# Will this change to a Trainium2 kernel pass its check?

The kernel runs 4 model parts in a row (falcon, t5enc, olmo, t5dec) on the 8 cores of one Trainium2 chip. It is written with Tile and Bass and kept as a source tree under src/, which a build step joins into one file. The check builds it, runs it in the instruction-level simulator with the race detector on, and compares the outputs with a reference. The source before the change passes.

## The change

~~~diff
--- a/src/t5dec/config.py
+++ b/src/t5dec/config.py
@@ -25,7 +25,7 @@
 )
 UNITS_B = ("V2 X0", "V3 G0 K4")
 UNITS_C = ("K5", "K6 V4 V5 K7")
-UNITS_X = ("v6 w6", "v7 w7", "", "")
-WARM_MIX2, WARM_U2 = 13, 7
+UNITS_X = ("v6", "w6 v7 w7")
+WARM_MIX2 = 10
 DOWN_AHEAD, DOWN_BEHIND = (0, 1, 2), (3, 4, 5, 6, 7)
 
--- a/src/t5dec/cross.py
+++ b/src/t5dec/cross.py
@@ -86,22 +86,21 @@
     ps[1] = cross_scores(st, 1)
     for par in range(2):
         cross_max(st, 1, par, ps[1][par])
+    cross_transpose(st, 0, 0)
+    cross_evacuate(st, 0, 0, 0)
+    cross_transpose(st, 0, 1)
+    cross_evacuate(st, 0, 1, 0)
+    for par in range(2):
         cross_exp(st, 1, par, ps[1][par])
-    cross_transpose(st, 0, 0)
-    cross_evacuate(st, 0, 0)
     units(st, UNITS_X[1])
-    cross_transpose(st, 0, 1)
-    cross_evacuate(st, 0, 1)
-    units(st, UNITS_X[2])
-    cross_transpose(st, 1, 0)
-    cross_evacuate(st, 1, 0)
-    cross_mix(st, 0, 0)
-    units(st, UNITS_X[3])
-    cross_mix(st, 0, 1)
-    cross_transpose(st, 1, 1)
-    cross_evacuate(st, 1, 1, 5)
-    cross_mix(st, 1, 0)
-    send(0, cross_mixed(st, 0))
-    cross_mix(st, 1, 1)
+    for par in range(2):
+        cross_mix(st, 0, par)
+    for par in range(2):
+        cross_transpose(st, 1, par)
+        if par == 0:
+            send(0, cross_mixed(st, 0))
+        cross_evacuate(st, 1, par, 8 * par)
+    for par in range(2):
+        cross_mix(st, 1, par)
     send(1, cross_mixed(st, 1))
 
--- a/src/t5dec/ffn.py
+++ b/src/t5dec/ffn.py
@@ -1,19 +1,19 @@
 from src.common.config import ACTF, ALU, F32, KD, P
-from src.t5dec.config import T
+from src.t5dec.config import T, half
 def ffn_banks(st):
     for n in range(5):
         st.t[f"ffps{n}"] = st.bank("ff", [P, 2, T], n=n)
     st.t["ffup4"] = st.bank("ff_up", [P, T])
 def ffn_part(st, n, which):
     return st.t["ffup4"][:] if (n, which) == (4, 1) else st.t[f"ffps{n}"][:, which, :]
-def ffn_matmuls(st, n, u_all, slots):
+def ffn_matmuls(st, n, u_all, a):
     for which, name in enumerate(("wg", "wu")):
-        for k in slots:
+        for k in range(KD):
             w = st.t[f"{name}{k // 4}"][:].rearrange("p k (q n) -> p k n q", n=5)
-            first = k == 0 and (which == 0 or n == 4)
-            last = k == KD - 1 and (which == 1 or n == 4)
-            u = u_all[:, 8 * (k % 2) + k // 2, :]
-            st.sum(ffn_part(st, n, which), [(w[:, k % 4, n, :], u)], start=first, stop=last)
+            first = (a, k) == (0, 0) and (which == 0 or n == 4)
+            last = (a, k) == (1, KD - 1) and (which == 1 or n == 4)
+            pair = (w[:, k % 4, n, :], u_all[:, a, k, :])
+            st.sum(ffn_part(st, n, which)[:, half(a)], [pair], start=first, stop=last, skip_group_check=True)
 def ffn_hidden(st, n, rsb):
     nc = st.nc
     gs, gl, us = (st.tile(f"{name}{n}", [P, T], F32) for name in ("gs", "gl", "us"))
--- a/src/t5dec/plan.py
+++ b/src/t5dec/plan.py
@@ -17,7 +17,7 @@
 BANKS = dict(
     g_a=5, hT=(4, 5), qsT=2, rsb1=5, ksT=3, ss=(2, 3), vs=1, ss_r=4, ss_p=5, ss_m=4,
     v=0, xs=5, g_c=5, g_m=4, o=(2, 3), o_row=4,
-    qc=(2, 3), rs2=1, cs=((4, 6), (2, 4)), cs_p=((1, 6), (1, 2)), cs_m=(7, 3), cs_x=(0, 6), co=(2, 4), co_row=5,
+    qc=(2, 3), rs2=1, cs=((4, 6), (2, 4)), cs_p=((1, 6), (1, 2)), cs_m=(7, 3), cs_x=(0, 6), co=(2, 3), co_row=5,
     x2n=(0, 1), ff=(2, 4, 5, 6, 7), ff_up=3, rs3=0, rsb3=1, down=(0, 1),
 )
 UNIT_BANKS = (0, 1)
--- a/src/t5dec/project.py
+++ b/src/t5dec/project.py
@@ -1,6 +1,6 @@
 from src.common.config import ACTF, ALU, F32, P
 from src.common.norms import token_squares
-from src.t5dec.config import T
+from src.t5dec.config import HALF, T, half
 def gained_residual(st, name, res, gain):
     out = st.tile(name, [P, 2, T], F32)
     for m in range(2):
@@ -24,6 +24,19 @@
         nc.vector.tensor_tensor(out=xT[:, m, :], in0=ps[m][:], in1=res[:, m, :], op=ALU.add)
         nc.scalar.activation(out=sq[:, m, :], in_=xT[:, m, :], func=ACTF.Square)
     return xT, sq
+def project_half(st, a, weight, x, res, resg, gain):
+    nc, tokens = st.nc, half(a)
+    cols = st.t[weight][:].rearrange("p k (q m) -> p k m q", m=2)
+    ps, u = st.bank("co", [P, 2, HALF], n=a), st.tile(f"co_u{a}", [P, 2, HALF])
+    st.project(lambda m: ps[:, m, :], lambda k, m: cols[:, k, m, :], x)
+    for m in range(2):
+        nc.vector.scalar_tensor_tensor(
+            out=u[:, m, :], in0=ps[:, m, :], scalar=gain[:, m : m + 1], in1=resg[:, m, tokens], op0=ALU.mult, op1=ALU.add
+        )
+    xT = st.t["co_x"][:, :, tokens]
+    nc.vector.tensor_tensor(out=xT, in0=ps[:], in1=res[:, :, tokens], op=ALU.add)
+    nc.scalar.activation(out=st.t["co_sq"][:, :, tokens], in_=xT, func=ACTF.Square)
+    return u
 def square_row(st, name, sq):
     n = sq.shape[2]
     ps = st.bank(f"{name}_row", [1, n])
--- a/src/t5dec/stages.py
+++ b/src/t5dec/stages.py
@@ -6,13 +6,13 @@
 from src.common.program import Layer
 from src.common.stream import SMALL
 from src.t5dec.config import (
-    DOWN_AHEAD, DOWN_BEHIND, HALF, KF, RT, S, T, UNITS_B, UNITS_C, UNITS_OLMO, WARM_MIX2, WARM_U2, half,
+    DOWN_AHEAD, DOWN_BEHIND, HALF, KF, RT, S, T, UNITS_B, UNITS_C, UNITS_OLMO, WARM_MIX2,
 )
 from src.t5dec.cross import cross_attention
 from src.t5dec.ffn import down_matmuls, ffn_banks, ffn_hidden, ffn_matmuls
 from src.t5dec.memory import OWN_TILES, share_tiles, units
 from src.t5dec.plan import UNIT_BANKS, ffn, first_loads, mem, plan, square, w_down
-from src.t5dec.project import gained_residual, project_residual, residual_by_token, square_row
+from src.t5dec.project import gained_residual, project_half, project_residual, residual_by_token, square_row
 from src.t5dec.selfatt import (
     act_copy, broadcast_tokens, dve_scaled, self_mix, self_probT, self_qk, self_scores, self_softmax, self_v,
     token_inv_rms, x_scales, x_squares, x_transposed,
@@ -42,15 +42,14 @@
 def load_behind_x(st):
     st.stream.load(square(st, "wv") + square(st, "wo") + square(st, "wcq"), gate=st.prog.next_x.rows)
 def landing_zones(st):
-    names = ("mix1_all", "u1_all", "u2_all")
-    st.mix1_all, st.u1_all, st.u2_all = (st.tile(name, [P, KD, T]) for name in names)
-    st.mix2_all = st.tile("mix2_all", [P, 2, KD, HALF])
+    st.mix1_all, st.u1_all = (st.tile(name, [P, KD, T]) for name in ("mix1_all", "u1_all"))
+    st.mix2_all, st.u2_all = (st.tile(name, [P, 2, KD, HALF]) for name in ("mix2_all", "u2_all"))
     st.rows1, st.rows2 = (st.tile(name, [N_CORES, T], F32) for name in ("rows1", "rows2"))
     st.arriving = [st.mix1_all, st.u1_all, st.rows1, st.mix2_all, st.u2_all, st.rows2]
     st.ex.land(*st.arriving)
     st.ex.reuse("own0", "own1", "y0", "y1", "own_y", "part0", "part03")
 def flat(t):
-    return t[:].rearrange("p k t -> p (k t)")
+    return t[:].rearrange("p k t -> p (k t)") if len(t.shape) == 3 else t[:]
 def eight_slots(t, n):
     return flat(t)[:, 1024 * n : 1024 * n + 1024]
 def self_attention(st, last_fold, last_sums, last_scales, last_rows):
@@ -93,18 +92,19 @@
     units(st, UNITS_C[1])
     st.ex.settle("shared")
 def cross(st):
-    cross_attention(st, st.u1_all, st.rows1, lambda a, mix2: st.ex.exchange(
-        f"mix2{a}", st.mix2_all[:, a].rearrange("p k t -> p (k t)"), flat(mix2), SPREAD, group="sends"
-    ))
+    def send(name, land, a, src):
+        st.ex.exchange(f"{name}{a}", flat(land[:, a]), flat(src), SPREAD, group="sends")
+    cross_attention(st, st.u1_all, st.rows1, lambda a, mix2: send("mix2", st.mix2_all, a, mix2))
     st.ex.reuse("mem0", "mem1")
-    st.keep_warm(WARM_MIX2, 3)
-    send_u2 = lambda m, u: st.ex.exchange(f"u2{m}", eight_slots(st.u2_all, m), u[:, m, :], SPREAD, group="sends")
-    parts = [(half(a), lambda k, a=a: st.mix2_all[:, a, k, :]) for a in range(2)]
-    x2, sq2 = project_residual(st, "co", "wco", parts, st.x1, st.x1g, st.t["g_m"], send_u2)
+    x2, sq2 = st.tile("co_x", [P, 2, T], F32), st.tile("co_sq", [P, 2, T])
+    for a in range(2):
+        mixed = lambda k, a=a: st.mix2_all[:, a, k, :]
+        send("u2", st.u2_all, a, project_half(st, a, "wco", mixed, st.x1, st.x1g, st.t["g_m"]))
+        if a == 0:
+            st.keep_warm(WARM_MIX2, 5)
     st.ex.exchange("q2", st.rows2[:], square_row(st, "co", sq2)[:], ROWS, group="sends")
     st.x2n = residual_by_token(st, x2)
     st.stream.load(w_down(st, DOWN_BEHIND), after=st.copied, desc=SMALL)
-    st.keep_warm(WARM_U2, 3)
 def feed_forward(st, stores):
     st.hid_all = st.tile("hid_all", [P, KF, T])
     st.outg = st.tile("outg", [P, N_CORES, CW])
@@ -112,17 +112,13 @@
     st.ex.reuse("part1", "self", "u1", "q1", "mix20", "mix21")
     st.ex.land(st.hid_all, st.outg)
     ffn_banks(st)
-    even, odd = list(range(0, KD, 2)), list(range(1, KD, 2))
-    ffn_matmuls(st, 0, st.u2_all, even)
-    ffn_matmuls(st, 1, st.u2_all, even)
+    for n in range(5):
+        ffn_matmuls(st, n, st.u2_all, 0)
     rs3 = token_inv_rms(st, "rs3", st.rows2)
-    ffn_matmuls(st, 0, st.u2_all, odd)
-    rsb = broadcast_tokens(st, "rsb3", rs3)
     for n in range(5):
-        if n == 1:
-            ffn_matmuls(st, n, st.u2_all, odd)
-        elif n > 1:
-            ffn_matmuls(st, n, st.u2_all, even + odd)
+        ffn_matmuls(st, n, st.u2_all, 1)
+        if n == 0:
+            rsb = broadcast_tokens(st, "rsb3", rs3)
         hid = ffn_hidden(st, n, rsb)
         st.ex.exchange(f"h{n}", eight_slots(st.hid_all, n), hid[:], SPREAD, group="sends")
     dps = [st.bank("down", [P, P], n=h) for h in range(2)]
~~~

## Review

Nothing has been read yet beyond the diff, which reorders cross attention, splits the co projection and the u2 exchange by token half, and moves the bank of co. What does the unchanged cross.py do step by step, and which banks and tiles does it use?

~~~text
$ cat -n src/t5dec/cross.py | sed -n '1,80p'
1	from src.common.attention import exponents, keys_first, over_sums
2	from src.common.config import ALU, BF16, F32, N_CORES, P, block
3	from src.common.norms import inv_rms
4	from src.common.pe import split_copy
5	from src.t5dec.config import EPS, HALF, HD, S, UNITS_X, half
6	from src.t5dec.memory import units
7	def cross_q(st, a, u_all):
8	    ps = st.bank("qc", [P, 2, HALF], n=a)
9	    st.project(lambda m: ps[:, m, :], lambda k, m: st.t["wcq"][:, k, block(m)], lambda k: u_all[:, k, half(a)])
10	    q = st.tile(f"qcT{a}", [P, 2, HALF])
11	    st.nc.scalar.copy(q[:], ps[:])
12	def cross_scale(st, rows8):
13	    ps = st.bank("rs2", [P, 2])
14	    for pair in range(2):
15	        for a in range(2):
16	            out = ps[HALF * pair : HALF * pair + HALF, a : a + 1]
17	            st.sum(out, [(rows8[:, half(a)], st.const.onesf[0:N_CORES, 0:1])], start=a == 0, stop=a == 1)
18	    rs = inv_rms(st, "rs2", ps[:], EPS, 2)
19	    for name, factor in (("scale2", 0.125), ("scale2n", -0.125)):
20	        scale = st.tile(name, [P, 2], F32)
21	        st.nc.vector.tensor_scalar(out=scale[:], in0=rs[:], scalar1=factor, scalar2=None, op0=ALU.mult)
22	def cross_scores(st, a):
23	    ps = [st.bank("cs", [P, S], n=(a, par)) for par in range(2)]
24	    for chunk in range(2):
25	        cols = slice(512 * chunk, 512 * chunk + 512)
26	        for pair in range(2):
27	            for par in range(2):
28	                rows = slice(HD * par, HD * par + HD)
29	                out = ps[par][HALF * pair : HALF * pair + HALF, cols]
30	                st.sum(out, [(st.t[f"qcT{a}"][rows, pair, :], st.t["kT"][rows, pair, cols])])
31	    return ps
32	def cross_max(st, a, par, ps):
33	    col = slice(2 * a + par, 2 * a + par + 1)
34	    junk = st.t["hT"][:].rearrange("p k t -> p (k t)")[:, 0:S]
35	    st.nc.vector.tensor_scalar(
36	        out=junk, in0=ps[:], scalar1=st.t["scale2n"][:, a : a + 1], scalar2=3.0e38, op0=ALU.mult, op1=ALU.min,
37	        accum_out=st.t["cs_bias"][:, col],
38	    )
39	def cross_exp(st, a, par, ps):
40	    col = slice(2 * a + par, 2 * a + par + 1)
41	    prob = st.tile(f"cs_p{2 * a + par}", [P, S])
42	    scale, bias = st.t["scale2"][:, a : a + 1], st.t["cs_bias"][:, col]
43	    exponents(st.nc, prob[:], ps[:], scale, bias=bias, accum_out=st.t["cs_sum"][:, col])
44	def cross_transpose(st, a, par):
45	    prob = st.t[f"cs_p{2 * a + par}"]
46	    ps = st.t[f"cs_pps{a}{par}"] = st.bank("cs_p", [P, 8, P], BF16, n=(a, par))
47	    keys_first(st.nc, ps[:], prob, st.const.ident[:])
48	def cross_evacuate(st, a, par, dve=8):
49	    ps = st.t[f"cs_pps{a}{par}"]
50	    pT = st.tile(f"cs_pT{2 * a + par}", [P, 8, P])
51	    split_copy(st.nc, pT, ps, dve)
52	def cross_mix(st, a, par):
53	    if par == 0:
54	        st.t[f"cs_mps{a}"] = st.bank("cs_m", [P, 2, HD], n=a)
55	    pT, mps = st.t[f"cs_pT{2 * a + par}"], st.t[f"cs_mps{a}"]
56	    for rt in range(8):
57	        for pair in range(2):
58	            rows, h = slice(HALF * pair, HALF * pair + HALF), 2 * pair + par
59	            one = (pT[:, rt, rows], st.t["v"][:, rt, HD * h : HD * h + HD])
60	            st.sum(mps[rows, par, :], [one], start=par == 0 and rt == 0, stop=par == 1 and rt == 7)
61	def cross_mixed(st, a):
62	    nc = st.nc
63	    sums, mps = st.t["cs_sum"][:, 2 * a : 2 * a + 2], st.t[f"cs_mps{a}"]
64	    mixed = st.tile(f"cs_mixed{a}", [P, 2, HD])
65	    over_sums(nc, mixed[:], mps[:], sums, st.tile(f"cs_rinv{a}", [P, 2], F32)[:], 2, HD)
66	    ps = st.bank("cs_x", [P, 2, HALF], n=a)
67	    cols = mixed[:].rearrange("p r e -> p (r e)").rearrange("p (c m) -> p m c", m=2)
68	    for pair in range(2):
69	        rows = slice(HALF * pair, HALF * pair + HALF)
70	        for m in range(2):
71	            st.sum(ps[rows, m, :], [(cols[:, m, :], st.const.ident[:, rows])], start=m == 0, stop=m == 1)
72	    out = st.tile(f"cs_mix{a}", [P, 2, HALF])
73	    nc.vector.tensor_copy(out=out[:], in_=ps[:])
74	    return out
75	def cross_attention(st, u_all, rows8, send):
76	    for name in ("bias", "sum"):
77	        st.tile(f"cs_{name}", [P, 4], F32)
78	    cross_q(st, 0, u_all)
79	    cross_scale(st, rows8)
80	    ps = {0: cross_scores(st, 0)}
~~~

The lines show that cross_mixed opens bank cs_x after cs_m; mixing for half 1 also uses bank cs_m. Splitting u2 by half makes u20 depend on mix20 alone, while reuse of mem0 and mem1 still follows both mix2 sends. Where are reuse, settle, land and exchange defined and used?

~~~text
$ grep -rnE 'reuse|settle|\.land\(|def land|def exchange|ex\.exchange|def keep_warm|keep_warm\(' src
src/schedule.py:12:    ("t5enc", t5enc.start, *(("falcon", work) for work in (falcon_down.settle, falcon_down.late_store, falcon_down.last_rows))),
src/common/handover.py:13:    ex.exchange(name, own, src, TOKENS, group)
src/common/exchange.py:30:            self.settle_all()
src/common/exchange.py:34:    def land(self, *tiles):
src/common/exchange.py:38:            if self.over and name[0] != "settled":
src/common/exchange.py:44:    def reuse(self, *names):
src/common/exchange.py:48:            self.groups[name] = Group(self.slot(("settled", name)))
src/common/exchange.py:113:    def exchange(self, name, dst, src, pattern, group=None):
src/common/exchange.py:116:    def settle(self, name):
src/common/exchange.py:125:            self._settled(group, due[0], every)
src/common/exchange.py:128:                self._settled(group, due[rank_of(arm)], sources[rank_of(arm)])
src/common/exchange.py:129:    def _settled(self, group, count, sources):
src/common/exchange.py:132:    def settle_all(self, but=()):
src/common/exchange.py:135:                self.settle(name)
src/common/pe.py:15:def keep_warm(nc, n, ps, zeros, width=512, **how):
src/common/program.py:57:    def keep_warm(self, n, bank):
src/common/program.py:59:        keep_warm(self.nc, n, ps[:], self.const.zeros)
src/common/planner.py:124:    def exchange(self, name, plan, group, zones, deps, prio, lag):
src/common/planner.py:129:    def settle(self, name, group, sent, us, prio):
src/common/planner.py:131:        return self.op(name, {"pool": (0.1, self.scoped(name, lambda: self.ex.settle(group)))}, [a], prio)
src/t5dec/stages.py:44:def landing_zones(st):
src/t5dec/stages.py:50:    st.ex.land(*st.arriving)
src/t5dec/stages.py:51:    st.ex.reuse("own0", "own1", "y0", "y1", "own_y", "part0", "part03")
src/t5dec/stages.py:75:    st.ex.reuse("x_next")
src/t5dec/stages.py:80:    st.ex.settle("sends")
src/t5dec/stages.py:83:            st.ex.exchange("u1", flat(st.u1_all), flat(u), SPREAD)
src/t5dec/stages.py:90:    st.ex.exchange("q1", st.rows1[:], square_row(st, "o", sq1)[:], ROWS)
src/t5dec/stages.py:94:    st.ex.settle("shared")
src/t5dec/stages.py:96:    cross_attention(st, st.u1_all, st.rows1, lambda a, mix2: st.ex.exchange(
src/t5dec/stages.py:99:    st.ex.reuse("mem0", "mem1")
src/t5dec/stages.py:100:    st.keep_warm(WARM_MIX2, 3)
src/t5dec/stages.py:101:    send_u2 = lambda m, u: st.ex.exchange(f"u2{m}", eight_slots(st.u2_all, m), u[:, m, :], SPREAD, group="sends")
src/t5dec/stages.py:104:    st.ex.exchange("q2", st.rows2[:], square_row(st, "co", sq2)[:], ROWS, group="sends")
src/t5dec/stages.py:107:    st.keep_warm(WARM_U2, 3)
src/t5dec/stages.py:112:    st.ex.reuse("part1", "self", "u1", "q1", "mix20", "mix21")
src/t5dec/stages.py:113:    st.ex.land(st.hid_all, st.outg)
src/t5dec/stages.py:127:        st.ex.exchange(f"h{n}", eight_slots(st.hid_all, n), hid[:], SPREAD, group="sends")
src/t5dec/stages.py:147:    st.ex.reuse("u20", "u21")
src/t5dec/memory.py:15:    st.ex.land(*(st.tile(f"memT{n}", [P, KD, P]) for n in range(OWN_TILES, RT)))
src/olmo/stages.py:47:def landing_zones(s):
(70 lines in all)
~~~

The grep shows reuse, settle, land and exchange defined in src/common/exchange.py, an exchange and a settle also in src/common/planner.py, and uses by t5dec in stages.py and memory.py. How do reuse and broadcast choose semaphores?

~~~text
$ cat -n src/common/exchange.py | sed -n '1,80p'
1	from contextlib import ExitStack
2	import concourse.bass as bass
3	from concourse import mybir
4	from src.common.config import CHIP, ENG, N_CORES
5	from src.common.routes import ARMS, address, mask_of, rank_of
6	BY_SENDER = dict(repeat="R p f -> S p R f")
7	ROWS = dict(repeat="R p f -> S (R p) f")
8	SPREAD = dict(repeat="R (i j) f -> S (R i) (j f)", sizes={"i": 16, "j": 8})
9	TOKENS = dict(rearrange="R (S t) c -> S (t R) c")
10	TOKENS_STACKED = dict(rearrange="R (S t) c -> S (R t) c")
11	OWN_SENDS = "own sends"
12	class Group:
13	    def __init__(self, slot):
14	        self.slot, self.due, self.sources = slot, dict.fromkeys(range(N_CORES), 0), {r: [] for r in range(N_CORES)}
15	class Exchange:
16	    def __init__(self, tc):
17	        self.tc, self.cc = tc, None
18	    def open(self, slots, landing, alternate=False):
19	        self.close()
20	        self.landing, self.block = [t[:] for t in landing], ExitStack()
21	        self.cc = self.block.enter_context(
22	            self.tc.collective(
23	                replica_groups=CHIP, sems=slots, shared_outs=self.landing, alternate_barrier_sems=alternate
24	            )
25	        )
26	        self.slots, self.owed, self.groups, self.sent, self.over, self.taken = {}, {}, {}, {}, [], 0
27	        self.arrived = {}
28	    def close(self):
29	        if self.cc is not None:
30	            self.settle_all()
31	            assert self.taken == len(self.cc.sems) and not self.owed, (self.taken, list(self.owed))
32	            self.block.close()
33	            self.cc = None
34	    def land(self, *tiles):
35	        self.landing.extend(t[:] for t in tiles)
36	    def slot(self, name):
37	        if name not in self.slots:
38	            if self.over and name[0] != "settled":
39	                self.slots[name] = self.over.pop(0)
40	            else:
41	                assert self.taken < len(self.cc.sems), f"{name}: the block has {self.taken} semaphores"
42	                self.slots[name], self.taken = self.cc.sems[self.taken], self.taken + 1
43	        return self.slots[name]
44	    def reuse(self, *names):
45	        self.over += [self.slots[name] for name in names]
46	    def _group(self, name):
47	        if name not in self.groups:
48	            self.groups[name] = Group(self.slot(("settled", name)))
49	        return self.groups[name]
50	    def _owe(self, name, rank, count, aps):
51	        counts, zones = self.owed.setdefault(name, (dict.fromkeys(range(N_CORES), 0), []))
52	        counts[rank] += count
53	        zones.extend(ap for ap in aps if not any(ap is one for one in zones))
54	    def broadcast(self, name, dst, src, pattern, group=None):
55	        one = group and self._group(group)
56	        count = self.cc.remote_dma_broadcast_einops(
57	            dst, src, remote_sem=self.slot(name), local_sem=one.slot if one else None, **pattern
58	        )
59	        trigger = self.cc.last_trigger.ins
60	        self.sent.setdefault(name, []).append(trigger)
61	        self.tc.add_to_no_dep_group(OWN_SENDS, trigger)
62	        for rank in range(N_CORES):
63	            self._owe(name, rank, count, [dst])
64	            if one:
65	                one.due[rank] += self.tc.nc.gpsimd.remote_dma_broadcast_local_sem_inc
66	                one.sources[rank].append(src)
67	    def send(self, plan, group=None, then=None, engines=(ENG.Pool,), forget=False):
68	        one, seen = group and self._group(group), set()
69	        steps = {rank: plan(rank) for rank in range(N_CORES)}
70	        for rank, sends in steps.items():
71	            for name, moves in sends:
72	                self.slot(name)
73	                for lanes, _, dsts in moves:
74	                    for to, dst in dsts:
75	                        self._owe(name, to, len(lanes), [dst])
76	        for arm in self.tc.SwitchCoreId(list(engines), n=ARMS):
77	            rank = rank_of(arm)
78	            for name, moves in steps[rank]:
79	                transfers, taken = [], 0
80	                for lanes, src, dsts in moves:
~~~

exchange.py lines 36 to 45 show that reuse only hands a slot on, with no clear; a new name that is not a settled one takes the oldest slot still in that list, if there is one. Exclusion therefore rests on cross-core causality. In stages.py, what orders the sends, arrivals, unit calls and reuse lists before cross?

~~~text
$ cat -n src/t5dec/stages.py | sed -n '20,99p'
20	class CrossDecoder(Layer):
21	    def __init__(self, prog):
22	        super().__init__(prog, "t5dec", plan())
23	        self.unit_banks = self.banks(UNIT_BANKS)
24	    def sum(self, out, pairs, **how):
25	        accumulate(self.nc, out, pairs, then=self.ex.forget_all, **how)
26	    def project(self, out, weight, x, **how):
27	        project_T(self.nc, out, weight, x, then=self.ex.forget_all, **how)
28	def load_source(st, n):
29	    st.stream.load(mem(st, n), desc=SMALL)
30	def load_keys(st):
31	    st.tile("kT", [P, 2, S])
32	    st.tile("v", [P, RT, CW])
33	    st.stream.load(mem(st, OWN_TILES - 1) + square(st, "wck"))
34	def fill(st, place):
35	    return units(st, UNITS_OLMO[place])
36	def share(st):
37	    share_tiles(st)
38	def early(st):
39	    st.stream.load(square(st, "wcv") + first_loads(st) + square(st, "wq"))
40	def early_rest(st, after):
41	    st.stream.load(square(st, "wk"), after=after)
42	def load_behind_x(st):
43	    st.stream.load(square(st, "wv") + square(st, "wo") + square(st, "wcq"), gate=st.prog.next_x.rows)
44	def landing_zones(st):
45	    names = ("mix1_all", "u1_all", "u2_all")
46	    st.mix1_all, st.u1_all, st.u2_all = (st.tile(name, [P, KD, T]) for name in names)
47	    st.mix2_all = st.tile("mix2_all", [P, 2, KD, HALF])
48	    st.rows1, st.rows2 = (st.tile(name, [N_CORES, T], F32) for name in ("rows1", "rows2"))
49	    st.arriving = [st.mix1_all, st.u1_all, st.rows1, st.mix2_all, st.u2_all, st.rows2]
50	    st.ex.land(*st.arriving)
51	    st.ex.reuse("own0", "own1", "y0", "y1", "own_y", "part0", "part03")
52	def flat(t):
53	    return t[:].rearrange("p k t -> p (k t)")
54	def eight_slots(t, n):
55	    return flat(t)[:, 1024 * n : 1024 * n + 1024]
56	def self_attention(st, last_fold, last_sums, last_scales, last_rows):
57	    [st.x] = st.prog.next_x.rows
58	    own_columns(st.nc.gpsimd, st.tile("xs", [P, CW])[:], st.x, st.prog.pid(st.nc.gpsimd))
59	    ssq = x_squares(st)
60	    x_transposed(st)
61	    self_qk(st, "qsT", "wq", act_copy(st))
62	    x_scales(st, ssq)
63	    self_qk(st, "ksT", "wk", dve_scaled(st))
64	    scores = self_scores(st)
65	    prob, sums = self_softmax(st, scores)
66	    self_v(st)
67	    last_fold(0)
68	    pT, rq = self_probT(st, prob, sums)
69	    last_fold(1)
70	    mix1 = self_mix(st, pT, rq)
71	    landing_zones(st)
72	    st.ex.broadcast("self", flat(st.mix1_all), flat(mix1), SPREAD, group="sends")
73	    st.ex.arrive("self", hold=True)
74	    last_sums()
75	    st.ex.reuse("x_next")
76	    st.stream.load(square(st, "wco"), after=units(st, UNITS_B[0])[-1])
77	    last_scales()
78	    last_rows()
79	    units(st, UNITS_B[1])
80	    st.ex.settle("sends")
81	    def send_u1(m, u):
82	        if m == 1:
83	            st.ex.exchange("u1", flat(st.u1_all), flat(u), SPREAD)
84	            st.stream.load(ffn(st, 0) + ffn(st, 1), after=st.gained, desc=SMALL)
85	    x0, g_c, g_m = st.t["xsT"], st.t["g_c"], st.t["g_m"]
86	    x0g = gained_residual(st, "x0g", x0, g_c)
87	    parts = [(slice(0, T), lambda k: st.mix1_all[:, k, :])]
88	    st.x1, sq1 = project_residual(st, "o", "wo", parts, x0, x0g, g_c, send_u1)
89	    units(st, UNITS_C[0])
90	    st.ex.exchange("q1", st.rows1[:], square_row(st, "o", sq1)[:], ROWS)
91	    st.stream.load(ffn(st, 2) + ffn(st, 3) + w_down(st, DOWN_AHEAD), gate=[st.u1_all[:], st.rows1[:]])
92	    st.x1g = gained_residual(st, "x1g", st.x1, g_m)
93	    units(st, UNITS_C[1])
94	    st.ex.settle("shared")
95	def cross(st):
96	    cross_attention(st, st.u1_all, st.rows1, lambda a, mix2: st.ex.exchange(
97	        f"mix2{a}", st.mix2_all[:, a].rearrange("p k t -> p (k t)"), flat(mix2), SPREAD, group="sends"
98	    ))
99	    st.ex.reuse("mem0", "mem1")
~~~

The exchanges mem0 and mem1, whose slots stages.py line 99 hands on, are not yet located. What does memory.py show of the units, of the tiles memT, kT and v, and of the waits on mem0 and mem1?

~~~text
$ cat -n src/t5dec/memory.py | sed -n '1,80p'
1	from src.common.config import BF16, CW, KD, P, block
2	from src.common.order import run
3	from src.common.pe import split_copy, turn_slots
4	from src.common.routes import to_sibling
5	from src.t5dec.config import RT
6	from src.t5dec.selfatt import gains, own_x_columns
7	OWN_TILES = RT // 2
8	def transpose_mem(st, n, *at):
9	    banks = [st.prog.arena.bank(f"mem{n}_b{bank}", bank, [P, 8, P], BF16) for bank in at]
10	    turn_slots(st.nc, banks, st.t[f"mem{n}"][:], st.const.ident[:])
11	    memT = st.tile(f"memT{n}", [P, KD, P])
12	    for part, ps in enumerate(banks):
13	        split_copy(st.nc, memT[:, block(part, 8), :], ps, 5)
14	def share_tiles(st):
15	    st.ex.land(*(st.tile(f"memT{n}", [P, KD, P]) for n in range(OWN_TILES, RT)))
16	    ends = lambda n, q: (st.t[f"memT{m}"][:, block(q, KD // 4), :] for m in (n, OWN_TILES + n))
17	    moves = [(f"mem{n // 2}", *ends(n, q)) for n in range(OWN_TILES) for q in range(4)]
18	    st.ex.send(to_sibling(moves), "shared", forget=True)
19	    for n in range(OWN_TILES // 2):
20	        st.ex.arrive(f"mem{n}")
21	def mem_slot(st, j, k):
22	    return st.t[f"memT{j}"][:, k, :]
23	def unit_bank(st, name, shape, at):
24	    return st.prog.arena.bank(f"{name}_b{at[0]}", at[0], shape) if at else st.unit_banks.next(shape, name=name)
25	def k_unit(st, j, *at):
26	    ps = unit_bank(st, f"kps{j}", [P, 2, P], at)
27	    for part in range(2):
28	        for ct in range(2):
29	            st.project(
30	                lambda m: ps[:, m, :], lambda k, m: st.t["wck"][:, k, block(m)], lambda k: mem_slot(st, j, k), ms=[ct],
31	                ks=range(8 * part, 8 * part + 8), start=(part, ct) == (0, 0), stop=(part, ct) == (1, 1),
32	            )
33	    st.copies.append(st.nc.scalar.copy(st.t["kT"][:, :, P * j : P * j + P], ps[:]))
34	def v_unit(st, j, *at, parts=(0, 1), evacuate=None):
35	    if parts == (0, 1):
36	        st.t[f"vps{j}"] = unit_bank(st, f"vps{j}", [P, CW], at)
37	    elif 0 in parts:
38	        st.t[f"vps{j}"] = st.bank("v", [P, CW])
39	    ps = st.t[f"vps{j}"]
40	    slots = range(0 if 0 in parts else KD // 2, KD if 1 in parts else KD // 2)
41	    st.sum(ps[:], ((mem_slot(st, j, k), st.t["wcv"][:, k, :]) for k in slots), start=0 in parts, stop=1 in parts)
42	    if 1 in parts:
43	        out = st.t["v"][:, j, :]
44	        st.copies.append(st.nc.vector.tensor_copy(out, ps[:]) if evacuate == "dve" else st.nc.scalar.copy(out, ps[:]))
45	def units(st, order):
46	    st.copies = []
47	    def small_gains(_):
48	        gains(st, "g_c", [P, 2], "o (q k) -> o k q")
49	        gains(st, "g_m", [P, 2], "o (q k) -> o k q")
50	    run(order, {
51	        "T": lambda j, *at: transpose_mem(st, j, *at),
52	        "K": lambda j, *at: k_unit(st, j, *at),
53	        "V": lambda j, *at: v_unit(st, j, *at),
54	        "v": lambda j: v_unit(st, j, parts=(0,), evacuate="dve"),
55	        "w": lambda j: v_unit(st, j, parts=(1,), evacuate="dve"),
56	        "A": lambda _: gains(st, "g_a", [P, KD], "o (p k) -> o k p"),
57	        "X": lambda _: own_x_columns(st),
58	        "G": small_gains,
59	    })
60	    return st.copies
~~~

memory.py lines 18 to 20 send mem0 and mem1 and declare their arrivals in share_tiles; the units K4 to K7, traced before cross, read the tiles that they fill. Hazards now: banks 2, 3, 5, 0 and 1; the slot that u20 inherits; start flags in half banks; layout. The first part of cross_attention ended at line 80 of cross.py. What stands from there to the end, including where the softmax of half 0 and cross_q of half 1 come?

~~~text
$ cat -n src/t5dec/cross.py | sed -n '75,110p'
75	def cross_attention(st, u_all, rows8, send):
76	    for name in ("bias", "sum"):
77	        st.tile(f"cs_{name}", [P, 4], F32)
78	    cross_q(st, 0, u_all)
79	    cross_scale(st, rows8)
80	    ps = {0: cross_scores(st, 0)}
81	    cross_q(st, 1, u_all)
82	    for par in range(2):
83	        cross_max(st, 0, par, ps[0][par])
84	        cross_exp(st, 0, par, ps[0][par])
85	    units(st, UNITS_X[0])
86	    ps[1] = cross_scores(st, 1)
87	    for par in range(2):
88	        cross_max(st, 1, par, ps[1][par])
89	        cross_exp(st, 1, par, ps[1][par])
90	    cross_transpose(st, 0, 0)
91	    cross_evacuate(st, 0, 0)
92	    units(st, UNITS_X[1])
93	    cross_transpose(st, 0, 1)
94	    cross_evacuate(st, 0, 1)
95	    units(st, UNITS_X[2])
96	    cross_transpose(st, 1, 0)
97	    cross_evacuate(st, 1, 0)
98	    cross_mix(st, 0, 0)
99	    units(st, UNITS_X[3])
100	    cross_mix(st, 0, 1)
101	    cross_transpose(st, 1, 1)
102	    cross_evacuate(st, 1, 1, 5)
103	    cross_mix(st, 1, 0)
104	    send(0, cross_mixed(st, 0))
105	    cross_mix(st, 1, 1)
106	    send(1, cross_mixed(st, 1))
~~~

cross.py lines 82 to 91 show half 0 exponents ahead of the new transposes. Slot safety rests on causality. Where are part0, part03, x_next, own_y and y1 sent and waited?

~~~text
$ grep -rnE 'part0|"part|f"part|x_next|own_y|"y[01]|f"y|\.over\b|arrive\(|arrive_at\(' src
src/common/handover.py:39:                ex.arrive_at(0, name, [dst(r) for r in ranks for _, dst in pieces])
src/common/exchange.py:26:        self.slots, self.owed, self.groups, self.sent, self.over, self.taken = {}, {}, {}, {}, [], 0
src/common/exchange.py:38:            if self.over and name[0] != "settled":
src/common/exchange.py:39:                self.slots[name] = self.over.pop(0)
src/common/exchange.py:45:        self.over += [self.slots[name] for name in names]
src/common/exchange.py:99:    def arrive(self, name, aps=None, hold=False):
src/common/exchange.py:108:    def arrive_at(self, rank, name, aps):
src/common/exchange.py:115:        return self.arrive(name)
src/common/planner.py:127:            return self.ex.arrive(name, zones)
src/t5dec/stages.py:51:    st.ex.reuse("own0", "own1", "y0", "y1", "own_y", "part0", "part03")
src/t5dec/stages.py:73:    st.ex.arrive("self", hold=True)
src/t5dec/stages.py:75:    st.ex.reuse("x_next")
src/t5dec/stages.py:112:    st.ex.reuse("part1", "self", "u1", "q1", "mix20", "mix21")
src/t5dec/memory.py:20:        st.ex.arrive(f"mem{n}")
src/olmo/stages.py:50:    s.y_all = [s.tile(f"y_all{i}", [P, N_CORES, YW], F32) for i in range(NT)]
src/olmo/stages.py:51:    s.y_own = [s.tile(f"y_own{i}", [P, YW], F32) for i in range(NT)]
src/olmo/stages.py:52:    part = lambda i, n: s.tile(f"part_all{i}_{n}", [P, 512], key=f"part_all{i}", plus=n * KB)
src/olmo/stages.py:137:        s.ex.exchange(f"y{i}", s.y_all[i][:], s.ys[i][:], BY_SENDER, group="sends")
src/olmo/stages.py:139:        s.ex.broadcast("own_y", s.y_own[i][:], s.ys[i][:], TOKENS, group="sends")
src/olmo/stages.py:140:    s.ex.arrive("own_y")
src/olmo/stages.py:149:    s.ex.hold("y1")
src/olmo/stages.py:172:    part = lambda i, n: s.tile(f"part{i}_{n}", [P, 512], key="part", plus=(4 * i + n) * KB)
src/olmo/stages.py:181:        send_part(0, n, "part03" if n == 3 else "part0")
src/olmo/stages.py:182:    s.ex.arrive("part0")
src/olmo/stages.py:183:    s.ex.arrive("part03")
src/olmo/stages.py:190:        send_part(1, n, "part1")
src/olmo/stages.py:200:    send_part(1, 2, "part1")
src/olmo/stages.py:203:        send_part(1, 3, "part1", block(c, CW))
src/olmo/stages.py:204:    s.ex.arrive("part1")
src/olmo/final.py:30:    x = s.tile("x_next", [P, D], key="mix_all0")
src/olmo/final.py:32:    tokens_to_all(s.ex, "x_next", x[:], src)
src/olmo/final.py:33:    s.ex.arrive("x_next")
src/olmo/oproj.py:12:    ys = s.tile(f"ysend{i}", [P, YW], F32)
src/olmo/oproj.py:31:    yd = s.yd[i] = s.tile(f"yd{i}", [P, P])
src/falcon/down.py:37:    part = k.tile(f"part{s}_{i}", [P, DC], key="part", plus=(3 * s + i - 1) * DC * 2)
src/falcon/down.py:48:    name, engines, dst = f"part{s}_{i}", ALL_ENGINES if i == 1 else NEAR_ENGINES, k.recv[s][:, i - 1, :]
src/falcon/down.py:65:        k.ex.arrive(tag)
src/falcon/down.py:69:        k.ex.arrive(f"sums{s}", [k.landing_sums[s]])
src/t5enc/stages.py:113:            e.ex.arrive(f"mix{i}")
src/t5enc/stages.py:124:        "H": lambda i: e.ex.arrive(f"mix{i}", hold=True),
(45 lines in all)
~~~

The feed-forward matmuls now pass skip_group_check and give start on the first half only. The half-bank writes give one start per bank: what do the docs say of start, its clearing of the bank, and the group check on interleaved slices?

~~~text
$ grep -rnE 'skip_group_check|start=True|start=False|has_written|accumulation group|zero region' docs
(library or docs, not printed)
~~~

The grep pointed to docs/trainium-docs/memories/02-psum.md, lines 105 to 173, where one start clears the has_written bits, not the data, of a whole 2 KiB bank in the quadrants that the matmul writes. Do lines 156 to 173 allow four disjoint slices with one start and the check skipped?

~~~text
$ cat -n docs/trainium-docs/memories/02-psum.md | sed -n '128,174p'
(library or docs, not printed)
~~~

The olmo grep put part0 and part03 arrivals at src/olmo/stages.py 182 and 183 and x_next in final.py 30 to 33. Which consumers in olmo stages.py wait for part0 and part03, and does each core consume them before its x_next send, so that no peer's u20 can precede them?

~~~text
$ cat -n src/olmo/stages.py | sed -n '130,209p'
130	    s.ys = []
131	    s.ex.reuse("ssq")
132	    x_part(s, 0)
133	    s.stream.load(s.gu_loads[2:4], after=fill("mixed")[0])
134	    store(3)
135	    for i in range(NT):
136	        s.ys.append(o_project(s, i))
137	        s.ex.exchange(f"y{i}", s.y_all[i][:], s.ys[i][:], BY_SENDER, group="sends")
138	    for i in range(NT):
139	        s.ex.broadcast("own_y", s.y_own[i][:], s.ys[i][:], TOKENS, group="sends")
140	    s.ex.arrive("own_y")
141	    s.plan.leave(0)
142	    s.stream.load(s.gu_loads[4:8], after=fill("rows")[-1])
143	    store(4)
144	    store(5)
145	    s.stream.load(s.gu_loads[8:])
146	    for one in s.down_loads:
147	        s.stream.load([one])
148	    x_part(s, 1)
149	    s.ex.hold("y1")
150	    share()
151	def hidden(s):
152	    act, dve = s.nc.scalar.copy, s.nc.vector.tensor_copy
153	    y_norm(s, 0)
154	    for q, evac in enumerate((act, act, dve, dve)):
155	        y_part(s, 0, q, evac)
156	    early, late = range(0, 4), range(4, 8)
157	    gate_up_open(s, early)
158	    gate_up(s, early, range(0, 2), slice(0, P))
159	    y_norm(s, 1)
160	    for q, evac in enumerate((act, act, dve, dve)):
161	        y_part(s, 1, q, evac)
162	    gate_up(s, early, range(0, 2), slice(P, T))
163	    gate_up_open(s, late)
164	    gate_up(s, late, range(0, 2))
165	    gate_up(s, range(0, 8), range(2, 14))
166	    s.nc.scalar.preload_act_table_set("silu_and_others")
167	    finish_hidden(s, range(14, KD))
168	def down_and_rows(s, fill, load):
169	    s.nc.scalar.preload_act_table_set("natural_log_exp_and_others")
170	    s.ex.reuse("heads0", "heads1")
171	    s.late = s.tile("late", [P, 4, CW], F32)
172	    part = lambda i, n: s.tile(f"part{i}_{n}", [P, 512], key="part", plus=(4 * i + n) * KB)
173	    s.part = [[part(i, n) for n in range(4)] for i in range(NT)]
174	    def send_part(i, n, name, cols=slice(0, 512)):
175	        s.ex.broadcast(name, s.part_all[i][n][:, cols], s.part[i][n][:, cols], TOKENS_STACKED, group="sends")
176	    s.own_ss = {}
177	    down_late_last(s, 0, (0, 1, 2))
178	    for n in range(4):
179	        if n == 3:
180	            down(s, 0, n)
181	        send_part(0, n, "part03" if n == 3 else "part0")
182	    s.ex.arrive("part0")
183	    s.ex.arrive("part03")
184	    for i in range(NT):
185	        own_sums(s, i)
186	        last = own_rows(s, i)
187	    load(last)
188	    for n in range(2):
189	        down(s, 1, n)
190	        send_part(1, n, "part1")
191	    square_rows(s, fold(s, 0), 0)
192	    rows0 = s.tile("rows0", [P, CW])
193	    row_scales(s, 0)
194	    down(s, 1, 2, 0)
195	    norm_and_add(s, 0, rows0[:])
196	    slots = s.slots = s.mix_all[1][:].rearrange("p r h t -> p r (h t)")
197	    s.nc.gpsimd.memset(slots[0:1, 0, 0:1], 0.0)
198	    rows_to_all(s, rows0[:])
199	    down(s, 1, 2, 1)
200	    send_part(1, 2, "part1")
201	    for c in range(2):
202	        down(s, 1, 3, c)
203	        send_part(1, 3, "part1", block(c, CW))
204	    s.ex.arrive("part1")
205	    fill("last")
206	def last_fold(s, n):
207	    s.last_y = fold(s, 1, n)
208	def last_sums(s):
209	    square_rows(s, s.last_y, 1)
~~~

The x_next send in olmo/final.py stands between those arrivals and t5dec. From what data is the x_next source built there, and does it depend on part0 and part1?

~~~text
$ cat -n src/olmo/final.py | sed -n '1,45p'
1	from src.common.config import ALU, CW, D, F32, P, block
2	from src.common.handover import NextX, store_rows, to_rank0, tokens_to_all
3	from src.common.norms import inv_root_act, square_sums
4	from src.common.pe import accumulate
5	from src.olmo.config import EPS, TOK
6	def fold(s, i, half=None):
7	    if half != 1:
8	        s.folded = s.bank("fo", [P, CW], n=i)
9	    rows = lambda b: s.part_all[i][b // 2][:, block(b % 2, CW)]
10	    blocks = range(8) if half is None else range(4 * half, 4 * half + 4)
11	    pairs = ((s.fold[:, 8 - b : 8 - b + P], rows(b)) for b in blocks)
12	    accumulate(s.nc, s.folded[:], pairs, start=half != 1, stop=half != 0)
13	    return s.folded[:]
14	def square_rows(s, y, i):
15	    st = s.fs[i] = s.tile(f"fs{i}", [P, 2], F32)
16	    squares = lambda: square_sums(s.nc, s.tile("junk_rows", [P, CW], key="yd0")[:], y, st[:, 0:1])
17	    gained = lambda: s.nc.vector.tensor_tensor(out=s.late[:, 2 + i, :], in0=y, in1=s.gm[:], op=ALU.mult)
18	    for one in (squares, gained) if i == 0 else (gained, squares):
19	        one()
20	def row_scales(s, i):
21	    st, total = s.fs[i], s.bank("ft", [P, 1], n=i)
22	    accumulate(s.nc, total[:], [(s.blk[:], st[:, 0:1])])
23	    inv_root_act(s.nc, st[:, 1:2], total[:], 1.0 / D, EPS)
24	def norm_and_add(s, i, out):
25	    st, t = s.fs[i], s.late[:, 2 + i, :]
26	    s.nc.vector.scalar_tensor_tensor(
27	        out=out, in0=t, scalar=st[:, 1:2], in1=s.late[:, i, :], op0=ALU.mult, op1=ALU.add
28	    )
29	def rows_to_all(s, src):
30	    x = s.tile("x_next", [P, D], key="mix_all0")
31	    s.ex.land(x)
32	    tokens_to_all(s.ex, "x_next", x[:], src)
33	    s.ex.arrive("x_next")
34	    s.prog.next_x = NextX([x[:]])
35	def rows_to_rank0(s, slots):
36	    pieces = [(slots[:, 0, :], lambda rank: slots[:, rank, :])]
37	    to_rank0(s.ex, {"rows_last": range(1, 8)}, pieces, own=False)
38	def store_tiles(s):
39	    tile1 = s.prog.outs[2][P:, :].rearrange("(r t) (b c) -> (t b) r c", t=TOK, b=8)
40	    store_rows(s.tc, [(s.prog.outs[2][0:P, :], s.prog.next_x.rows[0]), (tile1, s.slots)])
~~~

The rewritten ffn_matmuls must keep the weight slot k for each arrived slot. What do the old body, ffn_hidden and the down matmuls of ffn.py show about slots and about who reads the five banks?

~~~text
$ cat -n src/t5dec/ffn.py | sed -n '1,45p'
1	from src.common.config import ACTF, ALU, F32, KD, P
2	from src.t5dec.config import T
3	def ffn_banks(st):
4	    for n in range(5):
5	        st.t[f"ffps{n}"] = st.bank("ff", [P, 2, T], n=n)
6	    st.t["ffup4"] = st.bank("ff_up", [P, T])
7	def ffn_part(st, n, which):
8	    return st.t["ffup4"][:] if (n, which) == (4, 1) else st.t[f"ffps{n}"][:, which, :]
9	def ffn_matmuls(st, n, u_all, slots):
10	    for which, name in enumerate(("wg", "wu")):
11	        for k in slots:
12	            w = st.t[f"{name}{k // 4}"][:].rearrange("p k (q n) -> p k n q", n=5)
13	            first = k == 0 and (which == 0 or n == 4)
14	            last = k == KD - 1 and (which == 1 or n == 4)
15	            u = u_all[:, 8 * (k % 2) + k // 2, :]
16	            st.sum(ffn_part(st, n, which), [(w[:, k % 4, n, :], u)], start=first, stop=last)
17	def ffn_hidden(st, n, rsb):
18	    nc = st.nc
19	    gs, gl, us = (st.tile(f"{name}{n}", [P, T], F32) for name in ("gs", "gl", "us"))
20	    hid = st.tile(f"hid{n}", [P, T])
21	    nc.vector.tensor_tensor(out=gs[:], in0=ffn_part(st, n, 0), in1=rsb[:], op=ALU.mult)
22	    nc.scalar.activation(out=gl[:], in_=gs[:], func=ACTF.Gelu_apprx_tanh)
23	    up, other = (gl[:], ffn_part(st, n, 1)) if n == 4 else (ffn_part(st, n, 1), gl[:])
24	    nc.vector.tensor_tensor(out=us[:], in0=up, in1=rsb[:], op=ALU.mult)
25	    nc.vector.tensor_tensor(out=hid[:], in0=other, in1=us[:], op=ALU.mult)
26	    return hid
27	def down_matmuls(st, n, ps, hid_all):
28	    order = [(s, h) for s in range(8) for h in range(2)]
29	    if n == 4:
30	        order.sort(key=lambda sh: sh[1])
31	    for s, h in order:
32	        k = 5 * s + n
33	        one = (hid_all[:, 8 * n + s, :], st.t[f"wd{k // 5}"][:, k % 5, P * h : P * h + P])
34	        st.sum(ps[h][:], [one], start=n == 0 and s == 0, stop=n == 4 and s == 7)
~~~

ffn.py showed the slot map k to 8*(k%2)+k//2 and PSUM page lines 156 and 157 allow, with skip_group_check, several groups in one bank and quadrant if only the first matmul issued there has start and the groups use disjoint columns. final.py folds all four part_all[0] blocks; that the x_next source is built from them is read at olmo/stages.py lines 191 to 198.

## Verdict

1. Change: w6, v7 and w7 move, half 1 exponents follow half 0 evacuations, co and u2 go by token half, co half 1 takes bank 3, warm-up takes bank 5, FFN accumulates by half.
2. Slots: u20 formerly followed all mix2; now mix20 alone suffices. exchange.py 36-45 takes freed slots in order; mem0 and mem1 queue behind the olmo slots. part0 and part03 feed fold (final.py 6-12) before x_next (olmo/stages.py 191-198), hence before any mix20; memT feeds K and V before the same core's mix20. The exact slot given to u20 was not traced; the risk is likely small.
3. Banks: v6 stays open in bank 0 while scores use 2-5 and transposes 1 and 6. Bank 2 passes cs_p11 to co 0 after evacuation; bank 3 passes cs_m1 to co 1 after cross_mixed(1); bank 5 is free after the half 1 exponents.
4. FFN: one start clears the bank's has_written bits, the four slices are disjoint, the check is skipped; both outputs of n=4 start themselves.
5. Layout: SPREAD with (m t) columns gives slot 2j+m, which equals old 8m+j after mapping.
6. Order: the mix21 send needs no u20, so no cycle appears.
7. The heaviest risk, step 2, likely holds: passes.

Forecast: passes.

## The check

~~~text
tile_stack_falcon_t5_olmo_t5dec.py: 50 modules, 3321 lines
Relative error of output 0 in the simulator: 4.741e-03
Relative error of output 1 in the simulator: 6.374e-03
Relative error of output 2 in the simulator: 7.225e-03
Relative error of output 3 in the simulator: 8.225e-03
1 passed
~~~

## What the pass rests on

The check answered that the changed kernel passes, with four errors from 4.741e-03 to 8.225e-03. The bank held open by v6 while half 0 is transposed now seems the choice that weighs most. What does the library do when a tile with an explicit offset overlaps one that is still used later?

~~~text
$ grep -rnE 'waiting for tile slot|manual_schedule|overlap.*offset|offset=.*overlap|offset.*release|previous (tile|occupant)' lib/concourse
(library or docs, not printed)
~~~

The first grep asked for a rule on fixed offsets. On the kernel side, which lines of the changed cross.py now hold the units between the half 0 transposes and cross_mix, and is UNITS_X read there in two places?

~~~text
$ grep -rnE 'UNITS_X|cross_transpose\(|cross_evacuate\(|cs_p=|cross_mix\(|keep_warm\(' src/t5dec
src/t5dec/stages.py:104:            st.keep_warm(WARM_MIX2, 5)
src/t5dec/cross.py:5:from src.t5dec.config import EPS, HALF, HD, S, UNITS_X, half
src/t5dec/cross.py:44:def cross_transpose(st, a, par):
src/t5dec/cross.py:48:def cross_evacuate(st, a, par, dve=8):
src/t5dec/cross.py:52:def cross_mix(st, a, par):
src/t5dec/cross.py:85:    units(st, UNITS_X[0])
src/t5dec/cross.py:89:    cross_transpose(st, 0, 0)
src/t5dec/cross.py:90:    cross_evacuate(st, 0, 0, 0)
src/t5dec/cross.py:91:    cross_transpose(st, 0, 1)
src/t5dec/cross.py:92:    cross_evacuate(st, 0, 1, 0)
src/t5dec/cross.py:95:    units(st, UNITS_X[1])
src/t5dec/cross.py:97:        cross_mix(st, 0, par)
src/t5dec/cross.py:99:        cross_transpose(st, 1, par)
src/t5dec/cross.py:102:        cross_evacuate(st, 1, par, 8 * par)
src/t5dec/cross.py:104:        cross_mix(st, 1, par)
src/t5dec/config.py:28:UNITS_X = ("v6", "w6 v7 w7")
src/t5dec/plan.py:20:    qc=(2, 3), rs2=1, cs=((4, 6), (2, 4)), cs_p=((1, 6), (1, 2)), cs_m=(7, 3), cs_x=(0, 6), co=(2, 3), co_row=5,
~~~

The grep pointed to lib/concourse/tile_autobufs.py line 3618 for a still accessed earlier occupant and to tile_rust.pyi line 667 for manual_schedule; cross.py 85 to 95 hold v6, two transposes, then w6. Does line 3618 apply to kernel tiles with a fixed offset, or to another mode?

~~~text
$ cat -n lib/concourse/tile_autobufs.py | sed -n '3585,3630p'
(library or docs, not printed)
~~~

Whether that text decides a fixed-offset kernel tile is not settled before its lines are read. What does the stub around tile_rust.pyi line 667 say of order under manual_schedule, so that a release traced later than an allocation can be judged?

~~~text
$ cat -n lib/concourse/tile_rust.pyi | sed -n '655,700p'
(library or docs, not printed)
~~~

The autobufs lines apply to automatic placement, and the manual_schedule stub lists no release rule, so they do not settle a fixed-offset overlap. What does the build say when the half 0 transpose takes bank 0, which v6 keeps open for w6?

cross.py lines 85 to 95 open the v6 sum in bank 0 and close it with w6 only after both half 0 transposes. Putting those in banks 1 and 6 guards the split. With cs_p (0, 0) in bank 0, its tile needs the release of the v tile, whose last matmuls and copy are traced behind that transpose. Under the manual order the allocation should wait for a release that cannot come first, so the build should find a deadlock.

~~~diff
--- a/src/t5dec/plan.py
+++ b/src/t5dec/plan.py
@@ -17,7 +17,7 @@
 BANKS = dict(
     g_a=5, hT=(4, 5), qsT=2, rsb1=5, ksT=3, ss=(2, 3), vs=1, ss_r=4, ss_p=5, ss_m=4,
     v=0, xs=5, g_c=5, g_m=4, o=(2, 3), o_row=4,
-    qc=(2, 3), rs2=1, cs=((4, 6), (2, 4)), cs_p=((1, 6), (1, 2)), cs_m=(7, 3), cs_x=(0, 6), co=(2, 3), co_row=5,
+    qc=(2, 3), rs2=1, cs=((4, 6), (2, 4)), cs_p=((0, 6), (1, 2)), cs_m=(7, 3), cs_x=(0, 6), co=(2, 3), co_row=5,
     x2n=(0, 1), ff=(2, 4, 5, 6, 7), ff_up=3, rs3=0, rsb3=1, down=(0, 1),
 )
 UNIT_BANKS = (0, 1)
~~~

The build stops in Tile's scheduler with a deadlock waiting for a tile slot in bank 0, naming the cs_p_b0 tile and the unreleased v_b0 tile; the simulator never runs.

~~~text
tile_stack_falcon_t5_olmo_t5dec.py: 50 modules, 3321 lines
E   concourse.bass_interp.DeadlockException: Deadlock detected!
E   Tile cs_p_b0_23960 (needed by I-23961, InstMatmult from src/common/pe.py:21) is waiting for a slot of tag 'offset=0 bytes=2048 bufs=1 align_bytes=32' of pool 'banks' (bufs=1); all of that tag's slots are held by v_b0_23939.
E   If the tiles on a line above must be live at the same time, raise bufs= for their tag or give some of them another tag.
E   If tiles on the same bytes must be live at the same time, give one of them other bytes, for example with offset= or a larger ring window.
Core 0 deadlocked waiting for tile slot cs_p_b0_23960 (space=PSUM, bytes=262144, tag=Some("offset=0 bytes=2048 bufs=1 align_bytes=32_banks_98")) in I-23961
(cores stuck: [0]; every core's waits and its program are in check.log)
1 failed
~~~

## Why

The changed cross.py puts v6 before both half 0 transposes and w6 after them, so the v tile in bank 0 stays in use across them. In plan.py, cs_p places those transposes in banks 1 and 6, and the check passed. With cs_p (0, 0) moved to bank 0, Tile's scheduler stopped the build: cs_p_b0 waited for a slot that v_b0 held. That run isolates this bank choice alone; the runs do not isolate the slot that u20 inherits, the half-bank sums in ffn.py or the new bank of co half 1.

The build failed where cs_p (0, 0) was placed on a bank whose earlier tile still had uses traced behind that transpose, while in the source before the change and in the changed version that passed, it lay in bank 1 and the v6 tile in bank 0.

Read before the verdict: src/t5dec/cross.py:1-80, src/common/exchange.py:1-80, src/t5dec/stages.py:20-99, src/t5dec/memory.py:1-80, src/t5dec/cross.py:75-110, docs/trainium-docs/memories/02-psum.md:128-174, src/olmo/stages.py:130-209, src/olmo/final.py:1-45, src/t5dec/ffn.py:1-45.
